# Will this change to a Trainium2 kernel pass its check?

The kernel runs 3 model parts in a row (beit, dsv2, gptneo) on the 8 cores of one Trainium2 chip. It is written with Tile and Bass and kept as a source tree under src/, which a build step joins into one file. The check builds it, runs it in the instruction-level simulator with the race detector on, and compares the outputs with a reference. The source before the change passes.

## The change

~~~diff
--- a/src/beit/attention.py
+++ b/src/beit/attention.py
@@ -18,17 +18,21 @@
         for n in tiles:
             q = slice(n // 2 * 128, n // 2 * 128 + 128)
             nc.tensor.matmul(arena.bank(SCORES[n % 4]), t.qT[own[n % 2], q], t.kT[own[n % 2], :], start=False, stop=True).then_inc(s.pe, 1)
-    def mix(_):
+    def mix(i):
+        q = slice(i * 128, (i + 1) * 128)
         for r in range(4):
             for h in range(2):
-                mm = nc.tensor.matmul(arena.banks[4][own[h], :], t.v[:, r, own[h]], t.pt[:, h, r, :], start=r == 0, stop=r == 3)
+                mm = nc.tensor.matmul(arena.banks[4][own[h], q], t.v[:, r, own[h]], t.pt[:, h, r, q], start=r == 0, stop=r == 3)
         mm.then_inc(s.pe, 1)
-    def leave(_):
-        nc.scalar.activation(t.mixT[:], arena.bank(4), ACT.Identity, bias=c.cols_a[:, bv:bv + 1], scale=1.0).then_inc(s.act, 1)
+    def leave(i):
+        q = slice(i * 128, (i + 1) * 128)
+        nc.scalar.activation(t.mixT[:, q], arena.bank(4)[:, q], ACT.Identity, bias=c.cols_a[:, bv:bv + 1], scale=1.0).then_inc(s.act, 1)
+    of_v = []
     nc.tensor.wait_ge(s.dve, at[2] - 1)
     nc.tensor.wait_ge(s.act, at[1])
     at, left = attend(nc, arena, c, s, at, [512] * 8, SCORES, 2, scores, t.p, t.small[:, 8:40], (3, 7),
-                      lambda n: t.pt[:, n % 2, :, n // 2 * 128:n // 2 * 128 + 128], (0, 2, 4, 6), {0: (8, (6, 7))}, mix, leave,
-                      None, lambda n, pe, act: values(nc, arena, t, s, n, pe, act))
+                      lambda n: t.pt[:, n % 2, :, n // 2 * 128:n // 2 * 128 + 128], (0, 2, 4, 6),
+                      {0: (5, (0, 1)), 1: (6, (2, 3)), 2: (7, (4, 5)), 3: (8, (6, 7))}, mix, leave,
+                      (5, 6), lambda n, pe, act: values(nc, arena, t, s, n, pe, act, of_v))
     return at
 
--- a/src/beit/qkv.py
+++ b/src/beit/qkv.py
@@ -31,17 +31,20 @@
     nc.scalar.wait_ge(s.dve, dve + 1)
     nc.scalar.activation(t.kT[:], arena.bank(5), ACT.Identity, bias=c.cols_a[:, bk:bk + 1], scale=1.0).then_inc(s.act, 1)
     return pe + 4, act + 1, dve + 3, pool
-def values(nc, arena, t, s, r, pe, act):
+def values(nc, arena, t, s, r, pe, act, of_v):
     if r == 0:
         load = NUMBER["beit.wv"]
         nc.tensor.wait_ge(s.ring[load % RING], 16 * (load // RING + 1))
-    if r > 3:
+    if r == 4:
+        nc.scalar.wait_ge(s.pe, of_v[0])
+        nc.scalar.copy(t.v[:, :, :], arena.bank(5).rearrange("p (r e) -> p r e", r=4)).then_inc(s.act, 1)
+        return pe, act + 1
+    if r > 4:
         return pe, act
     mm = accumulate(nc, arena.bank(5)[:, r * 128:(r + 1) * 128], ((t.hT[:, k, r * 128:(r + 1) * 128], t.wv[:, k, :]) for k in range(8)))
     if r < 3:
         return pe, act
     mm.then_inc(s.pe, 1)
-    nc.scalar.wait_ge(s.pe, pe + 1)
-    nc.scalar.copy(t.v[:, :, :], arena.bank(5).rearrange("p (r e) -> p r e", r=4)).then_inc(s.act, 1)
-    return pe + 1, act + 1
+    of_v.append(pe + 1)
+    return pe + 1, act
 
--- a/src/beit/stages.py
+++ b/src/beit/stages.py
@@ -13,8 +13,13 @@
     nc.scalar.preload_act_table_set("natural_log_exp_and_others")
     done = {}
     with k.tc.tile_critical(name="loads_in", done=done):
+        consts.load_first(nc, c, s, k.ins)
         k.load(done, "beit.x0", "beit.hank1")
+        consts.load_columns(nc, c, s, k.ins)
         k.on_sp = nc.sync.partition_id()
+        nc.sync.nop().then_inc(s.sp, 1)
+        nc.scalar.nop().then_inc(s.act, 1)
+        done.update({(s.sp, 10): [c.rows_a[:], c.rows_b[:]], (s.act, 1): [c.first[:]]})
     with k.tc.tile_critical(name="pid_dve", done={(s.dve, 1): []}):
         k.on_dve = nc.vector.partition_id()
         nc.vector.nop().then_inc(s.dve, 1)
@@ -23,19 +28,18 @@
     with k.tc.tile_critical(name="own", done=done):
         out_proj.choose(nc, c, t, s, k.on_dve)
         done[(s.dve, 2)] = [t.sel[:], c.eye[:]]
-        k.pid = nc.gpsimd.partition_id()
-        nc.gpsimd.nop().then_inc(s.pool, 1)
-        done[(s.pool, 1)] = []
 def vectors(k):
     arena, c, s, t, done = k.arena, k.c, k.s, k.b, {}
     with k.tc.tile_critical(name="beit_vec", done=done):
         at = out_proj.vectors(k.nc, arena, c, t, s)
         settle(done, s, at, [t.lsa, t.lsr, t.bls, c.cols_a, c.ones, arena.banks[3]])
 def own_rows(k):
-    t, done = k.b, {}
+    nc, s, t, done = k.nc, k.s, k.b, {}
     with k.tc.tile_critical(name="beit_own", done=done):
-        out_proj.own_rows(k.nc, k.arena, t).then_inc(k.s.pe, 1)
-        done[(k.s.pe, 1)] = [t.sel[:], t.x[:], k.arena.banks[5][:]]
+        out_proj.own_rows(nc, k.arena, t).then_inc(s.pe, 1)
+        k.pid = nc.gpsimd.partition_id()
+        nc.gpsimd.nop().then_inc(s.pool, 1)
+        done.update({(s.pe, 1): [t.sel[:], t.x[:], k.arena.banks[5][:]], (s.pool, 1): []})
 def attention(k):
     nc, tc, arena, c, s, t = k.nc, k.tc, k.arena, k.c, k.s, k.b
     done = {}
@@ -45,8 +49,6 @@
         sp = stream.own(nc, s, done, dsv2_loads.own_tiles(k.d, k.ins, k.on_sp), k.d.wkvo, sp)
         k.load(done, "beit.wo", "dsv2.grow", sp)
         warm(nc, arena, c, 5, 12)
-        consts.load_first(nc, c, s, k.ins)
-        consts.load_columns(nc, c, s, k.ins)
         at = norm_in.run(nc, arena, c, t, s)
         done.update({(s.dve, at[2] + 1): [c.cols_a[:]], (s.dve, at[2] + 3): [c.cols_b[:]]})
         at = qkv.run(nc, arena, c, t, s, at)
@@ -64,7 +66,7 @@
         done = {}
         with tc.tile_critical(name="beit_out", done=done):
             nc.sync.wait_ge(s.pe, 1)
-            k.load(done, "beit.wdn", "dsv2.wg2")
+            k.load(done, "beit.wdn", "dsv2.lift")
             warm(nc, arena, c, 6, 8)
             at = out_proj.project(nc, arena, c, t, s)
             warm(nc, arena, c, 6, 8)
@@ -81,7 +83,7 @@
         done = {}
         with tc.tile_critical(name="beit_mlp", done=done):
             nc.sync.wait_ge(s.pe, 1)
-            k.load(done, "dsv2.wg0", "dsv2.wg0")
+            k.load(done, "dsv2.wg0", "gptneo.k1")
             warm(nc, arena, c, 6, 6)
             at = mlp.up(nc, arena, c, t, s)
             done[(s.pe, at[0])] = [t.wup[:], *[x[:] for x in mlp.landing(t)]]
--- a/src/common/consts.py
+++ b/src/common/consts.py
@@ -49,7 +49,7 @@
     for group, rows, sem in (("a", c.rows_a, s.cols_a), ("b", c.rows_b, s.cols_b)):
         at = 0
         for key, n in COLUMNS[group]:
-            nc.scalar.dma_start(rows[at:at + n, :], ins[key][:].rearrange("(k p) -> k p", p=P)).then_inc(sem, 16)
+            nc.sync.dma_start(rows[at:at + n, :], ins[key][:].rearrange("(k p) -> k p", p=P)).then_inc(sem, 16)
             at += n
 def load_first(nc, c, s, ins):
     for n, key in enumerate(("beit_g_a", "beit_b_a")):
--- a/src/common/order.py
+++ b/src/common/order.py
@@ -2,9 +2,9 @@
     "beit.x0", "beit.x1", "beit.x2", "beit.x3", "beit.wq", "beit.wk", "beit.wv", "beit.hank0", "beit.hank1",
     "dsv2.wqr", "beit.wo", "beit.wup",
     "beit.bor", "beit.lsr", "dsv2.cos", "dsv2.sin", "dsv2.grow",
-    "beit.wdn", "dsv2.lift", "dsv2.wg2",
-    "dsv2.wg0",
-    "gptneo.k0", "gptneo.k1", "dsv2.wo", "dsv2.wu0", "dsv2.wu2",
+    "beit.wdn", "dsv2.lift",
+    "dsv2.wg0", "dsv2.wo", "gptneo.k0", "gptneo.k1",
+    "dsv2.wu0", "dsv2.wg2", "dsv2.wu2",
     "dsv2.wg1", "dsv2.wu1", "dsv2.sg1", "dsv2.su1", "dsv2.wd0", "dsv2.wd1", "dsv2.wd2", "dsv2.wd3",
     "gptneo.wq", "gptneo.wk", "gptneo.wv", "gptneo.v0", "gptneo.v1", "gptneo.wo",
 )
--- a/src/common/softmax.py
+++ b/src/common/softmax.py
@@ -44,8 +44,8 @@
                 pe += form((n + 1) // group + ahead - 1)
             if fill is not None:
                 pe, act = fill(n, pe, act)
-            if idle is not None:
-                warm(nc, arena, c, idle, 1)
+            if idle is not None and n >= idle[1]:
+                warm(nc, arena, c, idle[0], 1)
         for h, ready in due:
             nc.scalar.wait_ge(s.pe, ready)
             leave(h)
@@ -71,6 +71,8 @@
             if n == last:
                 for i in tiles:
                     nc.tensor.wait_ge(*evac[i])
+                if h - 1 in left:
+                    nc.tensor.wait_ge(s.act, left[h - 1])
                 mix(h)
                 pe += 1
                 due.append((h, pe))
--- a/src/dsv2/stages.py
+++ b/src/dsv2/stages.py
@@ -14,8 +14,6 @@
     with tc.collective(replica_groups=EVERY, shared_outs=[x[:] for x in (t.lat, t.mix0, t.mix1)], sems=3) as cc:
         done = {}
         with tc.tile_critical(name="dsv2_entry", done=done):
-            nc.sync.wait_ge(s.pe, 3)
-            k.load(done, "gptneo.k0", "dsv2.wu2")
             warm(nc, arena, c, 4, 8)
             at = latents.norm(nc, arena, c, t, s)
             query.piece(nc, arena, t, 0)
@@ -32,6 +30,8 @@
         beit.rows(k)
         done = {}
         with tc.tile_critical(name="dsv2_mix", done=done):
+            nc.sync.wait_ge(s.pe, 1)
+            k.load(done, "dsv2.wu0", "dsv2.wu2")
             at = lift.run(nc, arena, c, t, s, k.on_dve)
             at, first = mix.run(nc, arena, c, t, s, at)
             done[(s.act, first)] = [t.mixs0[:]]
~~~

## Review

The change moves loads, semaphores and the PV mix of the first attention. How does src/beit/stages.py order its critical blocks, their done tables and semaphores before the change?

~~~text
$ cat -n src/beit/stages.py | sed -n '1,80p'
1	from src.beit import attention as mix
2	from src.beit import finish, loads, mlp, norm_in, out_proj, qkv
3	from src.common import consts, stream
4	from src.common.exchange import EVERY, gather, scatter
5	from src.common.sems import settle
6	from src.common.warm import warm
7	from src.dsv2 import loads as dsv2_loads
8	from src.dsv2 import start as dsv2
9	def flat(x):
10	    return x[:].rearrange("p r k c -> p r (k c)")
11	def start(k):
12	    nc, c, s, t, d = k.nc, k.c, k.s, k.b, k.d
13	    nc.scalar.preload_act_table_set("natural_log_exp_and_others")
14	    done = {}
15	    with k.tc.tile_critical(name="loads_in", done=done):
16	        k.load(done, "beit.x0", "beit.hank1")
17	        k.on_sp = nc.sync.partition_id()
18	    with k.tc.tile_critical(name="pid_dve", done={(s.dve, 1): []}):
19	        k.on_dve = nc.vector.partition_id()
20	        nc.vector.nop().then_inc(s.dve, 1)
21	    consts.build(nc, c)
22	    done = {}
23	    with k.tc.tile_critical(name="own", done=done):
24	        out_proj.choose(nc, c, t, s, k.on_dve)
25	        done[(s.dve, 2)] = [t.sel[:], c.eye[:]]
26	        k.pid = nc.gpsimd.partition_id()
27	        nc.gpsimd.nop().then_inc(s.pool, 1)
28	        done[(s.pool, 1)] = []
29	def vectors(k):
30	    arena, c, s, t, done = k.arena, k.c, k.s, k.b, {}
31	    with k.tc.tile_critical(name="beit_vec", done=done):
32	        at = out_proj.vectors(k.nc, arena, c, t, s)
33	        settle(done, s, at, [t.lsa, t.lsr, t.bls, c.cols_a, c.ones, arena.banks[3]])
34	def own_rows(k):
35	    t, done = k.b, {}
36	    with k.tc.tile_critical(name="beit_own", done=done):
37	        out_proj.own_rows(k.nc, k.arena, t).then_inc(k.s.pe, 1)
38	        done[(k.s.pe, 1)] = [t.sel[:], t.x[:], k.arena.banks[5][:]]
39	def attention(k):
40	    nc, tc, arena, c, s, t = k.nc, k.tc, k.arena, k.c, k.s, k.b
41	    done = {}
42	    with tc.tile_critical(name="beit_in", done=done):
43	        nc.sync.wait_ge(s.pe, 1)
44	        sp = k.load(done, "dsv2.wqr", "dsv2.wqr")
45	        sp = stream.own(nc, s, done, dsv2_loads.own_tiles(k.d, k.ins, k.on_sp), k.d.wkvo, sp)
46	        k.load(done, "beit.wo", "dsv2.grow", sp)
47	        warm(nc, arena, c, 5, 12)
48	        consts.load_first(nc, c, s, k.ins)
49	        consts.load_columns(nc, c, s, k.ins)
50	        at = norm_in.run(nc, arena, c, t, s)
51	        done.update({(s.dve, at[2] + 1): [c.cols_a[:]], (s.dve, at[2] + 3): [c.cols_b[:]]})
52	        at = qkv.run(nc, arena, c, t, s, at)
53	        at = mix.run(nc, arena, c, t, s, at)
54	        settle(done, s, at, [t.x, t.h, t.hT, t.stats, t.aggr, t.small, t.wq, t.wk, t.wv, t.qT, t.kT, t.v, t.p, t.pt, t.mixT, t.hank,
55	                             t.gb, c.eye, c.flip, c.ones, c.first, c.rows_a, c.rows_b, c.eps6, *arena.banks])
56	def feed_forward(k):
57	    nc, tc, arena, c, s, t = k.nc, k.tc, k.arena, k.c, k.s, k.b
58	    land = [t.mixr, *mlp.landing(t), t.yall0, t.yall1, t.yall2, t.yall3, k.d.hT, k.d.rall, k.d.wkv]
59	    with tc.collective(replica_groups=EVERY, shared_outs=[x[:] for x in land], sems=15) as cc:
60	        scatter(cc, 0, t.mixr[:], t.mixT[:], "R p (S c) -> S p R c")
61	        own_rows(k)
62	        vectors(k)
63	        dsv2.fold_query(k)
64	        done = {}
65	        with tc.tile_critical(name="beit_out", done=done):
66	            nc.sync.wait_ge(s.pe, 1)
67	            k.load(done, "beit.wdn", "dsv2.wg2")
68	            warm(nc, arena, c, 6, 8)
69	            at = out_proj.project(nc, arena, c, t, s)
70	            warm(nc, arena, c, 6, 8)
71	            at = out_proj.norm(nc, arena, c, t, s, at)
72	            done.update({(s.act, at[1] - 1): [t.hs0[:]], (s.dve, at[2] - 1): [t.hs1[:]], (s.act, at[1]): [t.hs2[:]], (s.dve, at[2]): [t.hs3[:]]})
73	            at = out_proj.turn_residual(nc, arena, c, t, s, at)
74	            settle(done, s, at, [t.mixr, t.wo, t.lsa, t.bor, t.x1, t.stats, t.aggr, t.small, t.hn, t.x1bT, t.bls, c.eye, c.eye32, c.halves, c.ones,
75	                                 c.cols_a, c.eps6, *[arena.banks[i] for i in (0, 2, 3, 4, 5, 6, 7)]])
76	        for p, (dst, src) in enumerate(zip(mlp.landing(t), (t.hs0, t.hs1, t.hs2, t.hs3))):
77	            gather(cc, (1, 2, 13, 14)[p], flat(dst), src[:].rearrange("p k c -> p (k c)"), hold=p == 3)
78	        dsv2.tables(k)
79	        dsv2.fold_own(k)
80	        gather(cc, 12, k.d.wkv[:], k.d.wkvs[:])
~~~

The lines showed critical blocks and tables, with the old column loads issued in beit_in. Which files does src/ hold?

~~~text
$ wc -l src/*
    1 src/NAME
   33 src/beit/attention.py
    3 src/beit/config.py
   53 src/beit/finish.py
   17 src/beit/loads.py
   46 src/beit/mlp.py
   47 src/beit/norm_in.py
   88 src/beit/out_proj.py
   59 src/beit/plan.py
   46 src/beit/qkv.py
  115 src/beit/stages.py
  206 src/build.py
   36 src/common/arena.py
   65 src/common/consts.py
   13 src/common/counts.py
   12 src/common/exchange.py
    6 src/common/norms.py
   11 src/common/order.py
   16 src/common/pe.py
   12 src/common/sems.py
   82 src/common/softmax.py
   18 src/common/stream.py
    3 src/common/warm.py
   34 src/dsv2/attention.py
    4 src/dsv2/config.py
   39 src/dsv2/down.py
   56 src/dsv2/experts.py
   23 src/dsv2/finish.py
   45 src/dsv2/latents.py
   25 src/dsv2/lift.py
   25 src/dsv2/loads.py
   50 src/dsv2/out_proj.py
   76 src/dsv2/plan.py
   29 src/dsv2/query.py
  112 src/dsv2/stages.py
   20 src/dsv2/start.py
   70 src/dsv2/weights.py
   41 src/gptneo/attention.py
    1 src/gptneo/config.py
   10 src/gptneo/loads.py
   28 src/gptneo/norm.py
   28 src/gptneo/out_proj.py
   30 src/gptneo/plan.py
   31 src/gptneo/qkv.py
   70 src/gptneo/stages.py
   15 src/gptneo/weights.py
    6 src/main.py
   48 src/schedule.py
   12 src/shards.py
 1916 total
~~~

The listing named src/common/stream.py. How does issue in stream.py count its loads and fill the done table?

~~~text
$ cat -n src/common/stream.py | sed -n '1,18p'
1	from src.common.order import NUMBER, ORDER
2	from src.common.sems import RING
3	def issue(nc, s, loads, done, first, last, at=0):
4	    numbers = range(NUMBER[first], NUMBER[last] + 1)
5	    for i, n in enumerate(numbers):
6	        dst, src, tensor = loads[ORDER[n]]
7	        if n >= RING:
8	            nc.sync.wait_ge(s.ring[n % RING], 16 * (n // RING))
9	        nc.sync.dma_start(dst, src).then_inc(s.ring[n % RING], 16)
10	        nc.sync.nop().then_inc(s.sp, 1)
11	        done[(s.sp, at + i + 1)] = [tensor[:]]
12	    return at + len(numbers)
13	def own(nc, s, done, pairs, tensor, at):
14	    for dst, src in pairs:
15	        nc.sync.dma_start(dst, src).then_inc(s.own, 16)
16	    nc.sync.nop().then_inc(s.sp, 1)
17	    done[(s.sp, at + 1)] = [tensor[:]]
18	    return at + 1
~~~

The listing named src/common/softmax.py. In what order does attend interleave scores, turns, mixes and leaves?

~~~text
$ cat -n src/common/softmax.py | sed -n '1,80p'
1	from concourse import mybir
2	from src.common.pe import turn
3	from src.common.warm import warm
4	ALU = mybir.AluOpType
5	ACT = mybir.ActivationFunctionType
6	AX = mybir.AxisListType
7	def attend(nc, arena, c, s, at, widths, ring, group, scores, p, m, turned, dst, on_act, after, mix, leave, idle=None, fill=None):
8	    pe, act, dve, pool = at
9	    count, ahead = len(widths), len(ring) // group
10	    of_scores, of_exp, evac, left, due = {}, {}, {}, {}, []
11	    def form(g):
12	        tiles = range(g * group, min((g + 1) * group, count))
13	        scores(tiles)
14	        for i, n in enumerate(tiles):
15	            of_scores[n] = pe + i + 1
16	        return len(tiles)
17	    for g in range(ahead):
18	        pe += form(g)
19	    for n in range(-1, count + 1):
20	        if n + 1 < count:
21	            sb, pn, k = arena.bank(ring[(n + 1) % len(ring)], widths[n + 1]), p[:, (n + 1) % 3, 0:widths[n + 1]], 4 * n + 4
22	            nc.vector.wait_ge(s.pe, of_scores[n + 1])
23	            nc.vector.tensor_reduce(m[:, k:k + 1], sb, AX.X, ALU.max, negate=True).then_inc(s.dve, 1)
24	            dve += 1
25	            nc.scalar.wait_ge(s.dve, dve)
26	            nc.scalar.activation(pn, sb, ACT.Exp, bias=m[:, k:k + 1], scale=1.0, accum_out=m[:, k + 1:k + 2]).then_inc(s.act, 1)
27	            act += 1
28	            of_exp[n + 1] = act
29	        if 0 <= n < count:
30	            pn, k, w = p[:, n % 3, 0:widths[n]], 4 * n, widths[n]
31	            nc.vector.wait_ge(s.act, of_exp[n])
32	            nc.vector.reciprocal(m[:, k + 2:k + 3], m[:, k + 1:k + 2]).then_inc(s.dve, 1)
33	            nc.vector.wait_ge(s.dve, dve + 1)
34	            nc.vector.tensor_scalar(pn, pn, m[:, k + 2:k + 3], None, ALU.mult).then_inc(s.dve, 1)
35	            dve += 2
36	            nc.tensor.wait_ge(s.dve, dve)
37	            if n >= 2:
38	                nc.tensor.wait_ge(*evac[n - 2])
39	            tp = arena.bank16(turned[n % 2])
40	            turn(nc, tp, (pn[:, r * 128:(r + 1) * 128] for r in range(w // 128)), c.eye).then_inc(s.pe, 1)
41	            pe += 1
42	            of_turn = pe
43	            if (n + 1) % group == 0 and n + 1 + (ahead - 1) * group < count:
44	                pe += form((n + 1) // group + ahead - 1)
45	            if fill is not None:
46	                pe, act = fill(n, pe, act)
47	            if idle is not None:
48	                warm(nc, arena, c, idle, 1)
49	        for h, ready in due:
50	            nc.scalar.wait_ge(s.pe, ready)
51	            leave(h)
52	            act += 1
53	            left[h] = act
54	        due = []
55	        if n >= 1:
56	            w = widths[n - 1]
57	            src = arena.bank16(turned[(n - 1) % 2])[:, 0:w].rearrange("p (r t) -> p r t", t=128)
58	            if n - 1 in on_act:
59	                nc.scalar.wait_ge(s.pe, before_turn)
60	                nc.scalar.copy(dst(n - 1), src).then_inc(s.act, 1)
61	                act += 1
62	                evac[n - 1] = (s.act, act)
63	            else:
64	                nc.vector.wait_ge(s.pe, before_turn)
65	                nc.vector.tensor_copy(dst(n - 1), src).then_inc(s.dve, 1)
66	                dve += 1
67	                evac[n - 1] = (s.dve, dve)
68	        if n >= 0:
69	            before_turn = of_turn
70	        for h, (last, tiles) in after.items():
71	            if n == last:
72	                for i in tiles:
73	                    nc.tensor.wait_ge(*evac[i])
74	                mix(h)
75	                pe += 1
76	                due.append((h, pe))
77	    for h, ready in due:
78	        nc.scalar.wait_ge(s.pe, ready)
79	        leave(h)
80	        act += 1
~~~

The listing named src/dsv2/plan.py. Where are the tiles of the second stage placed?

~~~text
$ cat -n src/dsv2/plan.py | sed -n '1,76p'
1	from src.common.arena import BF16, F32
2	TABLE = {
3	    "dsv2.wqr": ("raw", 0, [128, 16, 384], BF16),
4	    "dsv2.wkv": ("raw", 12288, [128, 8, 576], BF16),
5	    "dsv2.wkvo": ("raw", 21504, [128, 2, 576], BF16),
6	    "dsv2.wkvs": ("raw", 23808, [128, 576], BF16),
7	    "dsv2.wqc": ("attn", 0, [128, 8, 512], BF16),
8	    "dsv2.lift": ("attn", 17408, [128, 4, 512], BF16),
9	    "dsv2.wo": ("attn", 21504, [128, 16, 256], BF16),
10	    "dsv2.wg": ("gate", 0, [128, 16, 880], BF16),
11	    "dsv2.wu": ("up", 0, [128, 16, 880], BF16),
12	    "dsv2.wd": ("down", 0, [128, 7, 2048], BF16),
13	    "dsv2.half": ("act", 2048, [128, 3, 384], F32),
14	    "dsv2.halfo": ("act", 2048, [128, 576], F32),
15	    "dsv2.gown": ("const", 9984, [128, 2], F32),
16	    "dsv2.qtab": ("const", 3200, [128, 384], F32),
17	    "dsv2.cs": ("const", 4736, [128, 3, 128], BF16),
18	    "dsv2.kcs": ("const", 5504, [64, 128], BF16),
19	    "dsv2.cst": ("const", 7296, [128, 2, 96], BF16),
20	    "dsv2.tab": ("const", 7680, [128, 384], BF16),
21	    "dsv2.town": ("const", 8448, [128, 64], BF16),
22	    "dsv2.grow": ("const", 8960, [1, 384], BF16),
23	    "dsv2.gates": ("const", 5760, [128, 2, 384], BF16),
24	    "dsv2.lsrc": ("const", 7296, [128, 5, 64], BF16),
25	    "dsv2.latn": ("const", 7936, [64, 512], BF16),
26	    "dsv2.krot": ("const", 8960, [64, 2, 64], BF16),
27	    "dsv2.ktmp": ("const", 9216, [64, 2, 64], F32),
28	    "dsv2.small": ("const", 9728, [128, 64], F32),
29	    "dsv2.hT": ("attn", 8192, [128, 4, 8, 2, 64], BF16),
30	    "dsv2.rall": ("act", 0, [1, 8, 64], F32),
31	    "dsv2.rq": ("act", 2048, [128, 384], F32),
32	    "dsv2.lat": ("early", 8192, [128, 8, 5, 64], BF16),
33	    "dsv2.mix0": ("early", 13312, [128, 8, 384], BF16),
34	    "dsv2.mix1": ("early", 19456, [128, 8, 384], BF16),
35	    "dsv2.resid": ("early", 25600, [128, 6, 2, 64], BF16),
36	    "dsv2.qn": ("early", 27648, [128, 2, 384], BF16),
37	    "dsv2.qr": ("early", 29184, [128, 2, 384], BF16),
38	    "dsv2.kn": ("early", 30720, [128, 2, 384], BF16),
39	    "dsv2.v": ("early", 32256, [128, 3, 256], BF16),
40	    "dsv2.pt": ("early", 33792, [128, 2, 3, 384], BF16),
41	    "dsv2.p": ("early", 38400, [128, 3, 384], BF16),
42	    "dsv2.latv": ("act", 2048, [128, 4, 384], BF16),
43	    "dsv2.mixs0": ("act", 5120, [128, 384], BF16),
44	    "dsv2.mixs1": ("act", 5888, [128, 384], BF16),
45	    "dsv2.x2T": ("raw", 24576, [128, 2, 384], F32),
46	    "dsv2.residg": ("act", 6656, [128, 2, 384], BF16),
47	    "dsv2.xgs0": ("early", 35328, [128, 192], BF16),
48	    "dsv2.xgs1": ("early", 35712, [128, 192], BF16),
49	    "dsv2.xgs2": ("early", 36096, [128, 384], BF16),
50	    "dsv2.sq": ("early", 36864, [128, 2, 384], BF16),
51	    "dsv2.ssrow": ("early", 38400, [1, 384], F32),
52	    "dsv2.x2n": ("act", 5376, [128, 3, 256], F32),
53	    "dsv2.xg0": ("early", 0, [128, 8, 384], BF16),
54	    "dsv2.xg1": ("early", 6144, [128, 8, 384], BF16),
55	    "dsv2.ssall": ("early", 40960, [8, 384], F32),
56	    "dsv2.rst": ("early", 27648, [128, 384], F32),
57	    "dsv2.rstg": ("early", 29184, [128, 2, 384], F32),
58	    "dsv2.t1": ("early", 32256, [128, 2, 384], F32),
59	    "dsv2.t2": ("early", 35328, [128, 2, 384], F32),
60	    "dsv2.sil": ("early", 38400, [128, 2, 384], BF16),
61	    "dsv2.hid": ("act", 0, [128, 7, 384], BF16),
62	    "dsv2.ysrc0": ("early", 13312, [128, 2048], BF16),
63	    "dsv2.ysrc1": ("early", 17408, [128, 2048], BF16),
64	    "dsv2.ysrc2": ("early", 21504, [128, 2048], BF16),
65	    "dsv2.yall0": ("gate", 0, [128, 8, 256], BF16),
66	    "dsv2.yall1": ("gate", 4096, [128, 8, 256], BF16),
67	    "dsv2.y16all": ("gate", 12288, [128, 8, 256], BF16),
68	    "dsv2.y1all0": ("up", 0, [128, 8, 256], BF16),
69	    "dsv2.y1all1": ("up", 4096, [128, 8, 256], BF16),
70	    "dsv2.y1all2": ("up", 8192, [128, 8, 256], BF16),
71	    "dsv2.four": ("up", 12288, [128, 4, 256], F32),
72	    "dsv2.y16s": ("gate", 22016, [128, 16, 16], BF16),
73	    "dsv2.y1n0": ("gate", 25088, [128, 256], BF16),
74	    "dsv2.y1n1": ("gate", 25600, [128, 256], BF16),
75	    "dsv2.y1n2": ("gate", 26112, [128, 256], BF16),
76	}
~~~

The order table moves dsv2.wo ahead of gptneo.k0 and gptneo.k1, and these two are now issued in beit_mlp. Which lines place the gptneo tiles and name their loads?

~~~text
$ grep -rnE '\("(raw|attn|gate|up|down|early|act|const)"|"gptneo\.|k0|k1' src/gptneo
src/gptneo/norm.py:27:    nc.scalar.wait_ge(*h.mark("act", nc.scalar.activation(t.rst[:], arena.bank(6, 16), ACT.Ln, bias=c.eps5[:], scale=1.0 / 2048)))
src/gptneo/norm.py:28:    return h.mark("act", nc.scalar.activation(t.rst[:], t.rst[:], ACT.Exp, scale=-0.5))
src/gptneo/plan.py:3:    "gptneo.kp": ("raw", 0, [128, 2, 16, 128], BF16),
src/gptneo/plan.py:4:    "gptneo.vp": ("raw", 8192, [128, 2, 16, 128], BF16),
src/gptneo/plan.py:5:    "gptneo.wq": ("raw", 16384, [128, 16, 256], BF16),
src/gptneo/plan.py:6:    "gptneo.wk": ("attn", 0, [128, 16, 256], BF16),
src/gptneo/plan.py:7:    "gptneo.wv": ("attn", 8192, [128, 16, 256], BF16),
src/gptneo/plan.py:8:    "gptneo.wo": ("attn", 16384, [128, 2, 2048], BF16),
src/gptneo/plan.py:9:    "gptneo.oall": ("gate", 16384, [128, 8, 256], BF16),
src/gptneo/plan.py:10:    "gptneo.xT": ("up", 20480, [128, 16, 16], BF16),
src/gptneo/plan.py:11:    "gptneo.cen": ("up", 20992, [128, 16, 16], F32),
src/gptneo/plan.py:12:    "gptneo.sq": ("up", 22016, [128, 16, 16], BF16),
src/gptneo/plan.py:13:    "gptneo.hg": ("up", 23040, [128, 16, 17], BF16),
src/gptneo/plan.py:14:    "gptneo.rst": ("up", 23584, [128, 16], F32),
src/gptneo/plan.py:15:    "gptneo.qf": ("up", 23808, [128, 32], F32),
src/gptneo/plan.py:16:    "gptneo.qb": ("up", 23936, [128, 32], BF16),
src/gptneo/plan.py:17:    "gptneo.vn": ("up", 24000, [128, 32], F32),
src/gptneo/plan.py:18:    "gptneo.prod": ("up", 24128, [128, 32], F32),
src/gptneo/plan.py:19:    "gptneo.sT": ("up", 24256, [128, 32], F32),
src/gptneo/plan.py:20:    "gptneo.pT": ("up", 24384, [128, 32], BF16),
src/gptneo/plan.py:21:    "gptneo.mix": ("up", 24448, [128, 32], BF16),
src/gptneo/plan.py:22:    "gptneo.small": ("up", 24512, [32, 16], F32),
src/gptneo/plan.py:23:    "gptneo.diag": ("up", 24576, [32, 32], F32),
src/gptneo/plan.py:24:    "gptneo.p": ("up", 24704, [32, 128], BF16),
src/gptneo/plan.py:25:    "gptneo.os": ("up", 24960, [128, 16, 16], BF16),
src/gptneo/plan.py:26:    "gptneo.xb": ("up", 25472, [128, 16, 16], F32),
src/gptneo/plan.py:27:    "gptneo.o": ("up", 26496, [128, 2, 128], BF16),
src/gptneo/plan.py:28:    "gptneo.pe": ("up", 27008, [32, 129], F32),
src/gptneo/plan.py:29:    "gptneo.kn": ("up", 27552, [128, 32], F32),
src/gptneo/attention.py:22:    nc.vector.wait_ge(*h.mark("act", nc.scalar.activation(t.pe[:], sc, ACT.Exp, bias=m[:, 0:1], accum_out=m[:, 1:2])))
src/gptneo/attention.py:27:    tp, share, out = arena.bank16(5)[:, 0:32], arena.bank(7, 32), arena.bank(6, 32)
src/gptneo/attention.py:28:    for load in (NUMBER["gptneo.v0"], NUMBER["gptneo.v1"]):
src/gptneo/weights.py:6:    load = NUMBER[f"gptneo.k{h}"]
src/gptneo/weights.py:11:        tp = arena.bank16(BANKS[n % 2])
src/gptneo/out_proj.py:11:    load = NUMBER["gptneo.wo"]
src/gptneo/loads.py:7:            out[f"gptneo.{name}{h}"] = (w[:, h, :, :], ins[key][:, h, :, :].rearrange("b s e -> s b e"), w)
src/gptneo/loads.py:9:        out["gptneo." + name] = (w[:], tiles(ins["gptneo_w_" + name[1]][:, :]), w)
src/gptneo/qkv.py:9:    w, load = getattr(t, name), NUMBER["gptneo." + name]
~~~

The v copy moves to a later fill step. How does attention.py set banks, the at counts and the values fill?

~~~text
$ cat -n src/beit/attention.py | sed -n '1,33p'
1	from concourse import mybir
2	from src.beit.qkv import values
3	from src.common.consts import first_column
4	from src.common.order import NUMBER
5	from src.common.sems import RING
6	from src.common.softmax import attend
7	ACT = mybir.ActivationFunctionType
8	SCORES = (0, 1, 2, 6)
9	def run(nc, arena, c, t, s, at):
10	    bv = first_column("beit_b_v")
11	    own = (slice(0, 64), slice(64, 128))
12	    for n in (NUMBER["beit.hank0"], NUMBER["beit.hank1"]):
13	        nc.tensor.wait_ge(s.ring[n % RING], 16 * (n // RING + 1))
14	    def scores(tiles):
15	        for n in tiles:
16	            lo = 384 - 128 * (n // 2)
17	            nc.tensor.matmul(arena.bank(SCORES[n % 4]), c.flip[:], t.hank[:, n % 2, lo:lo + 512], start=True, stop=False)
18	        for n in tiles:
19	            q = slice(n // 2 * 128, n // 2 * 128 + 128)
20	            nc.tensor.matmul(arena.bank(SCORES[n % 4]), t.qT[own[n % 2], q], t.kT[own[n % 2], :], start=False, stop=True).then_inc(s.pe, 1)
21	    def mix(_):
22	        for r in range(4):
23	            for h in range(2):
24	                mm = nc.tensor.matmul(arena.banks[4][own[h], :], t.v[:, r, own[h]], t.pt[:, h, r, :], start=r == 0, stop=r == 3)
25	        mm.then_inc(s.pe, 1)
26	    def leave(_):
27	        nc.scalar.activation(t.mixT[:], arena.bank(4), ACT.Identity, bias=c.cols_a[:, bv:bv + 1], scale=1.0).then_inc(s.act, 1)
28	    nc.tensor.wait_ge(s.dve, at[2] - 1)
29	    nc.tensor.wait_ge(s.act, at[1])
30	    at, left = attend(nc, arena, c, s, at, [512] * 8, SCORES, 2, scores, t.p, t.small[:, 8:40], (3, 7),
31	                      lambda n: t.pt[:, n % 2, :, n // 2 * 128:n // 2 * 128 + 128], (0, 2, 4, 6), {0: (8, (6, 7))}, mix, leave,
32	                      None, lambda n, pe, act: values(nc, arena, t, s, n, pe, act))
33	    return at
~~~

What does qkv.py issue before and in values on each engine?

~~~text
$ cat -n src/beit/qkv.py | sed -n '1,46p'
1	from concourse import mybir
2	from src.beit import config
3	from src.beit.norm_in import ON_ACT
4	from src.common.consts import first_column, keep_columns, turn_columns
5	from src.common.order import NUMBER
6	from src.common.pe import accumulate
7	from src.common.sems import RING
8	ALU = mybir.AluOpType
9	ACT = mybir.ActivationFunctionType
10	def run(nc, arena, c, t, s, at):
11	    pe, act, dve, pool = at
12	    bq, bk = first_column("beit_b_q"), first_column("beit_b_k")
13	    for n in (NUMBER["beit.wq"], NUMBER["beit.wk"]):
14	        nc.tensor.wait_ge(s.ring[n % RING], 16 * (n // RING + 1))
15	    for k in range(8):
16	        on_act = sum(j in ON_ACT for j in range(k + 1))
17	        nc.tensor.wait_ge(s.act, act - 4 + on_act)
18	        nc.tensor.wait_ge(s.dve, dve - 4 + k + 1 - on_act)
19	        for bank, w in ((4, t.wq), (5, t.wk)):
20	            mm = nc.tensor.matmul(arena.bank(bank), w[:, k, :], t.hT[:, k, :], start=k == 0, stop=k == 7)
21	            if k == 7:
22	                mm.then_inc(s.pe, 1)
23	    turn_columns(nc, arena, c, s, "a", 7)
24	    turn_columns(nc, arena, c, s, "b", 3)
25	    nc.vector.wait_ge(s.pe, pe + 3)
26	    keep_columns(nc, arena, c, s, "a", 7)
27	    nc.vector.wait_ge(s.dve, dve + 1)
28	    nc.vector.tensor_scalar(t.qT[:], arena.bank(4), c.cols_a[:, bq:bq + 1], config.SCALE, ALU.add, ALU.mult).then_inc(s.dve, 1)
29	    nc.vector.wait_ge(s.pe, pe + 4)
30	    keep_columns(nc, arena, c, s, "b", 3)
31	    nc.scalar.wait_ge(s.dve, dve + 1)
32	    nc.scalar.activation(t.kT[:], arena.bank(5), ACT.Identity, bias=c.cols_a[:, bk:bk + 1], scale=1.0).then_inc(s.act, 1)
33	    return pe + 4, act + 1, dve + 3, pool
34	def values(nc, arena, t, s, r, pe, act):
35	    if r == 0:
36	        load = NUMBER["beit.wv"]
37	        nc.tensor.wait_ge(s.ring[load % RING], 16 * (load // RING + 1))
38	    if r > 3:
39	        return pe, act
40	    mm = accumulate(nc, arena.bank(5)[:, r * 128:(r + 1) * 128], ((t.hT[:, k, r * 128:(r + 1) * 128], t.wv[:, k, :]) for k in range(8)))
41	    if r < 3:
42	        return pe, act
43	    mm.then_inc(s.pe, 1)
44	    nc.scalar.wait_ge(s.pe, pe + 1)
45	    nc.scalar.copy(t.v[:, :, :], arena.bank(5).rearrange("p (r e) -> p r e", r=4)).then_inc(s.act, 1)
46	    return pe + 1, act + 1
~~~

On t.v, mix(0) at n=5 waits for evac[0] and evac[1] in softmax.py. Who else calls attend or sets idle?

~~~text
$ grep -rnE 'attend\(|idle|\.pid|left\b|values\(' src
src/gptneo/stages.py:50:def attend(k):
src/schedule.py:44:        gptneo.attend(k)
src/common/arena.py:15:assert all(a + n <= END - BASE for a, n in REGIONS.values())
src/common/consts.py:27:    for group in COLUMNS.values():
src/common/softmax.py:7:def attend(nc, arena, c, s, at, widths, ring, group, scores, p, m, turned, dst, on_act, after, mix, leave, idle=None, fill=None):
src/common/softmax.py:10:    of_scores, of_exp, evac, left, due = {}, {}, {}, {}, []
src/common/softmax.py:47:            if idle is not None:
src/common/softmax.py:48:                warm(nc, arena, c, idle, 1)
src/common/softmax.py:53:            left[h] = act
src/common/softmax.py:81:        left[h] = act
src/common/softmax.py:82:    return (pe, act, dve, pool), left
src/beit/stages.py:26:        k.pid = nc.gpsimd.partition_id()
src/beit/attention.py:30:    at, left = attend(nc, arena, c, s, at, [512] * 8, SCORES, 2, scores, t.p, t.small[:, 8:40], (3, 7),
src/beit/attention.py:32:                      None, lambda n, pe, act: values(nc, arena, t, s, n, pe, act))
src/beit/qkv.py:34:def values(nc, arena, t, s, r, pe, act):
src/dsv2/stages.py:81:        at = out_sums.last_tokens(nc, arena, t, s, k.pid)
src/dsv2/attention.py:31:    (pe, act, dve, pool), left = attend(
src/dsv2/attention.py:34:    return (pe, act, dve, pool), left[0]
src/build.py:68:        self.imports = list(dict.fromkeys([m for m, _, _ in self.names.values()] + list(self.modules.values())))
src/build.py:170:    for m in LOADED.values():
~~~

What does src/dsv2/attention.py pass to attend for after, idle and leave?

~~~text
$ cat -n src/dsv2/attention.py | sed -n '1,34p'
1	import concourse.bass as bass
2	from concourse import mybir
3	from src.common.consts import first_column
4	from src.common.softmax import attend
5	ALU = mybir.AluOpType
6	def residual(nc, c, t, s, pid):
7	    g = first_column("dsv2_g_m")
8	    nc.vector.tensor_copy(t.resid[:].unsqueeze(1), t.hT[:, bass.ds(pid % 4, 1), 2:8, :, :]).then_inc(s.dve, 1)
9	    nc.vector.wait_ge(s.dve, 1)
10	    for m in range(2):
11	        nc.vector.tensor_scalar(t.residg[:, m, :].rearrange("p (r c) -> p r c", r=6), t.resid[:, :, m, :],
12	                                c.cols_b[:, g + m:g + m + 1], None, ALU.mult)
13	def run(nc, arena, c, t, s, at):
14	    def scores(tiles):
15	        n = tiles[0]
16	        h, i = n // 3, n % 3
17	        q, out = slice(i * 128, (i + 1) * 128), arena.bank(n % 3, 128 * (i + 1))
18	        nc.tensor.matmul(out, t.qn[:, h, q], t.kn[:, h, 0:128 * (i + 1)], start=True, stop=False)
19	        nc.tensor.matmul(out[:, q], c.eye[:], c.mask[:], start=False, stop=False)
20	        nc.tensor.matmul(out, t.qr[:, h, q], t.lat[:, 2:4 + 2 * i, 4, :], start=False, stop=True).then_inc(s.pe, 1)
21	    def mix(h):
22	        out = arena.bank(5 + h, 384)
23	        for r in range(3):
24	            mm = nc.tensor.matmul(out[:, r * 128:384], t.v[:, r, h * 128:(h + 1) * 128], t.pt[:, h, r, r * 128:384],
25	                                  start=r == 0, stop=r == 2)
26	        mm.then_inc(s.pe, 1)
27	    def leave(h):
28	        nc.scalar.copy((t.mixs0, t.mixs1)[h][:], arena.bank(5 + h, 384)).then_inc(s.act, 1)
29	    nc.tensor.wait_ge(s.act, at[1])
30	    nc.tensor.wait_ge(s.dve, at[2])
31	    (pe, act, dve, pool), left = attend(
32	        nc, arena, c, s, at, [128, 256, 384] * 2, (0, 1, 2), 1, scores, t.p, t.small[:, 4:28], (4, 7),
33	        lambda n: t.pt[:, n // 3, 0:n % 3 + 1, n % 3 * 128:n % 3 * 128 + 128], (1, 4), {0: (3, (1, 2)), 1: (6, (4, 5))}, mix, leave)
34	    return (pe, act, dve, pool), left[0]
~~~

dsv2/attention.py passes no idle, and mixes at n 3 and 6, leaving at 4, so the new left wait is met there. wqr lies under gptneo.k0 at raw 0. In which blocks does start.py run fold_query, tables and fold_own, and what do their done tables release?

~~~text
$ cat -n src/dsv2/start.py | sed -n '1,20p'
1	from src.common.sems import settle
2	from src.dsv2 import config, weights
3	def fold_own(k):
4	    s, t, done = k.s, k.d, {}
5	    with k.tc.tile_critical(name="dsv2_fold", done=done):
6	        at = weights.fold_own(k.nc, k.c, t, s, k.on_dve)
7	        settle(done, s, at, [t.gown, t.halfo, t.wkvo, t.wkvs, k.c.cols_b])
8	def fold_query(k):
9	    s, t, done = k.s, k.d, {}
10	    with k.tc.tile_critical(name="dsv2_fold_q", done=done):
11	        at = weights.fold_query(k.nc, k.c, t, s)
12	        settle(done, s, at, [t.half, t.wqr, t.wqc, k.c.cols_b])
13	def tables(k):
14	    s, t, done = k.s, k.d, {}
15	    with k.tc.tile_critical(name="dsv2_tables", done=done):
16	        at = weights.tables(k.nc, k.arena, k.c, t, s, config.SCALE, k.on_dve)
17	        settle(done, s, at, [t.cs, t.cst, t.kcs, t.tab, t.town, t.grow, t.gates, t.qtab, k.c.eye, k.c.ones,
18	                             *[k.arena.banks[i] for i in (1, 6, 7)]])
19	def landing(k):
20	    return [k.d.hT[:, p, :, :, :] for p in range(4)]
~~~

What does warm.py access, since idle now warms bank 5 from n=6?

~~~text
$ cat -n src/common/warm.py | sed -n '1,3p'
1	def warm(nc, arena, c, bank, n):
2	    for _ in range(n):
3	        nc.tensor.matmul(arena.bank(bank), c.ones[:], c.eye[:].unsqueeze(1).broadcast_to([128, 4, 128]), start=True, stop=True)
~~~

warm.py line 3 writes the whole named bank; at n=6 src/common/softmax.py line 38 first waits for evac[4], which ScalarE issues after the copy of t.v, so bank 5 is covered. mix(0) at n=5 stands before that wait. Does the check report the read of t.v?

## Verdict

1. The change splits the beit mix into four, moves the t.v copy to fill step 4, and moves loads.
2. Before, mix ran at n=8 and waited for evac[6], a ScalarE count after the t.v copy of fill step 3 (softmax.py 58-62, 72-74).
3. Now ScalarE issues exp(5), then the copy, in iteration 4. mix(0) is issued in iteration 5. TensorE waits there for the scaling of tile 5, whose VectorE chain waits on ScalarE only up to of_exp[5] (line 31), before the copy; for evac[3], a VectorE count; and for evac[0] and evac[1], both older. No new scores are formed at n=5 (line 43: 8 < 8 is false). So the matmul reads t.v with nothing ordering it after the copy.
4. Bank 5: warm starts at n=6, after the wait for evac[4], which follows the copy. That closes bank 5.
5. Bank 4: mix(i) waits left[i-1], set at line 53 before line 70 runs; no cycle. dsv2 passes no idle and leaves at n=4 before mix(1). That closes bank 4.
6. Loads: numbers come from NUMBER; loads_in counts 9+1=10 on s.sp. gptneo.k0 lies at raw 0 over wqr, which fold_query settles before beit_mlp; dsv2.wo at attn 21504 starts where lift ends (17408+4096). No fault seen; Tile's own ordering of whole tiles is not shown, so this part is likely sound.
7. Item 3 weighs most: a data race on t.v.

Forecast: data race.

## The check

~~~text
tile_stack_beit_dsv2_gptneo.py: 47 modules, 1769 lines
E   concourse.bass_interp.WorkerRaceCondition: Worker process crashed during simulation: 1 (exit code 1), 2 (exit code 1), 3 (exit code 1), 4 (exit code 1), 5 (exit code 1), 6 (exit code 1), 7 (exit code 1), 8 (exit code 1)
E   Worker 1 raised bass_rust.RaceCondition: Single-core race (core 0)
E   READ(timed_kernel/beit.v_120) without proper synchronization with prior op WRITE(timed_kernel/beit.v_120) which is Activation instruction #24, but this READ is only synchronized with Activation instructions through #23.
E   Prior Instruction I-671 : ACT TensorCopy wait:S[pe]>=21 out=[dt.bfloat16@timed_kernel/beit.v_120_set:[[512, 128], [1, 512]]] in=[dt.float32@bank5_set:[[512, 128], [1, 512]]]  update:S[act]++1 layer=timed_kernel
E   Current Instruction I-692 :  PE Matmult wait:S[dve]>=34 out=[dt.float32@bank4_set:[[512, 64], [1, 128]]] in=[dt.bfloat16@timed_kernel/beit.pt_122_set:[[4096, 128], [1, 128]], dt.bfloat16@timed_kernel/beit.v_120_set:[[512, 128], [1, 64]]] start_tensor_calc=True stop_tensor_calc=False tile_size=(128, 64) tile_position=(0, 0)  layer=timed_kernel
E   Prior WRITE AP: PhysicalAccessPattern(ap=[[512, 128], [1, 512]], offset=0, dtype=dt.bfloat16, dynamic_ap_info=None, memref='timed_kernel/beit.v_120', memsetref='timed_kernel/beit.v_120_set', shape_register=None, bass_ap=None)
E   Current READ AP: PhysicalAccessPattern(ap=[[512, 128], [1, 64]], offset=0, dtype=dt.bfloat16, dynamic_ap_info=None, memref='timed_kernel/beit.v_120', memsetref='timed_kernel/beit.v_120_set', shape_register=None, bass_ap=None)
E   Shadow view of prior WRITE:325
E   Shadow view of current READ:327
E   Prior Instruction Traceback:
E     File "test_sim_stack_beit_dsv2_gptneo.py", line 1161, in test_tile_stack_beit_dsv2_gptneo
E       _rtest()
E     File "test_sim_stack_beit_dsv2_gptneo.py", line 867, in test_tile_stack_beit_dsv2_gptneo
E       _ret = tile_stack_beit_dsv2_gptneo_kernel(tc, ins, outs)
E     File "src/main.py:6, in tile_stack_beit_dsv2_gptneo_kernel
E       schedule__run(tc, ins, outs)
E     File "src/schedule.py:30, in schedule__run
E       beit_stages__attention(k)
E     File "src/beit/stages.py:55, in beit_stages__attention
E       at = beit_attention__run(nc, arena, c, t, s, at)
E     File "src/beit/attention.py:33, in beit_attention__run
E       at, left = common_softmax__attend(nc, arena, c, s, at, [512] * 8, beit_attention__SCORES, 2, scores, t.p, t.small[:, 8:40], (3, 7),
E     File "src/common/softmax.py:46, in common_softmax__attend
E       pe, act = fill(n, pe, act)
E     File "src/beit/attention.py:36, in <lambda>
E       (5, 6), lambda n, pe, act: beit_qkv__values(nc, arena, t, s, n, pe, act, of_v))
E     File "src/beit/qkv.py:40, in beit_qkv__values
E       nc.scalar.copy(t.v[:, :, :], arena.bank(5).rearrange("p (r e) -> p r e", r=4)).then_inc(s.act, 1)
E   Current Instruction Traceback:
E     File "test_sim_stack_beit_dsv2_gptneo.py", line 1161, in test_tile_stack_beit_dsv2_gptneo
E       _rtest()
E     File "test_sim_stack_beit_dsv2_gptneo.py", line 867, in test_tile_stack_beit_dsv2_gptneo
E       _ret = tile_stack_beit_dsv2_gptneo_kernel(tc, ins, outs)
E     File "src/main.py:6, in tile_stack_beit_dsv2_gptneo_kernel
E       schedule__run(tc, ins, outs)
E     File "src/schedule.py:30, in schedule__run
E       beit_stages__attention(k)
E     File "src/beit/stages.py:55, in beit_stages__attention
E       at = beit_attention__run(nc, arena, c, t, s, at)
E     File "src/beit/attention.py:33, in beit_attention__run
...
E     File "src/beit/attention.py:25, in mix
E       mm = nc.tensor.matmul(arena.banks[4][own[h], q], t.v[:, r, own[h]], t.pt[:, h, r, q], start=r == 0, stop=r == 3)
E   caused by RuntimeError: in instruction I-692: OpDebugInfo(OpDebugInfoData { op_name: None, tensorizer_id: None, filename: Some("tile_stack_beit_dsv2_gptneo.py"), lineno: Some(384), bass_funcname: Some("beit_attention__run.<locals>.mix"), kernel_name: Some("test_tile_stack_beit_dsv2_gptneo:timed_kernel"), 
E   (The other workers' errors are in this exception's `raised`, and on stderr.)
1 failed
~~~

## Finding the cause

The check answered that the read of t.v is reported: I-692 on PE reads it, synchronized with Activation only through instruction 23, while the copy is instruction 24. Does an explicit wait of TensorE for the count of that copy, before the first mix, make the kernel pass?

The race detector names PE Matmult I-692, the first matmul of mix(0), reading beit.v while the ScalarE copy I-671 (Activation instruction 24) is ordered for it only through instruction 23. In src/common/softmax.py the exp of tile 5 is issued on ScalarE in iteration 4 before fill(4), which issues the copy of t.v. At n=5 TensorE waits for the scaling of tile 5, which rests on the exp, then for evac[3] on VectorE, then for evac[0] and evac[1], both from before the copy. Two parts of the change meet here: qkv.py moves the copy from r=3 to r=4, and attention.py lets mix(0) run at n=5 after tiles (0, 1), where mix formerly ran at n=8 and waited for evac[6].

~~~diff
--- a/src/beit/attention.py
+++ b/src/beit/attention.py
@@ -19,6 +19,8 @@
             q = slice(n // 2 * 128, n // 2 * 128 + 128)
             nc.tensor.matmul(arena.bank(SCORES[n % 4]), t.qT[own[n % 2], q], t.kT[own[n % 2], :], start=False, stop=True).then_inc(s.pe, 1)
     def mix(i):
+        if i == 0:
+            nc.tensor.wait_ge(s.act, of_v[1])
         q = slice(i * 128, (i + 1) * 128)
         for r in range(4):
             for h in range(2):
--- a/src/beit/qkv.py
+++ b/src/beit/qkv.py
@@ -38,6 +38,7 @@
     if r == 4:
         nc.scalar.wait_ge(s.pe, of_v[0])
         nc.scalar.copy(t.v[:, :, :], arena.bank(5).rearrange("p (r e) -> p r e", r=4)).then_inc(s.act, 1)
+        of_v.append(act + 1)
         return pe, act + 1
     if r > 4:
         return pe, act
~~~

The kernel likely passes. TensorE now waits at n=5 for the ScalarE count of the copy of t.v; the copy itself waits only for the value matmuls of iteration 3, so no cycle arises, and later mixes follow on the same engine.

~~~text
tile_stack_beit_dsv2_gptneo.py: 47 modules, 1772 lines
Relative error of output 0 in the simulator: 3.510e-03
Relative error of output 1 in the simulator: 5.937e-03
Relative error of output 2 in the simulator: 6.653e-03
1 passed
~~~

The fix was run again with one part left out at a time (lines of the changed kernel):
- src/beit/attention.py:22: needed; without it: E   concourse.bass_interp.WorkerRaceCondition: Worker process crashed during simulation: 1 (exit code 1), 2 (exit code 1), 3 (exit code 1), 4 (exit code 1), 5 (exit code 1), 6 (exit code 1), 7 (exit c
- src/beit/qkv.py:41: needed; without it: E   IndexError: list index out of range

## Why

In src/beit/qkv.py the change moves the ScalarE copy into t.v from fill step 3 to fill step 4, where it is issued after the exp of tile 5. In src/beit/attention.py the first mix moves from n=8 to n=5, where TensorE's waits reach ScalarE only up to that exp. The race detector reported the matmul's read of beit.v as synchronized with Activation instructions through 23, while the copy is 24. With a TensorE wait on s.act for the copy's count before mix(0), the kernel passed; without it, WorkerRaceCondition returned. The runs do not isolate the later copy from the earlier mix.

In these versions, the first beit mix held where TensorE had waited for a ScalarE count at or past the copy of t.v, and failed where its waits reached only earlier ScalarE counts.

Read before the verdict: src/beit/stages.py:1-80, src/common/stream.py:1-18, src/common/softmax.py:1-80, src/dsv2/plan.py:1-76, src/beit/attention.py:1-33, src/beit/qkv.py:1-46, src/dsv2/attention.py:1-34, src/dsv2/start.py:1-20, src/common/warm.py:1-3.
